# Will this change to a Trainium2 kernel pass its check?

The kernel runs 3 model parts in a row (w2v, aftf, olmo1) on the 8 cores of one Trainium2 chip. It is written with Tile and Bass and kept as a source tree under src/, which a build step joins into one file. The check builds it, runs it in the instruction-level simulator with the race detector on, and compares the outputs with a reference. The source before the change passes.

## The change

~~~diff
--- a/src/schedule.py
+++ b/src/schedule.py
@@ -45,7 +45,7 @@
         project.norm(K, A)
         project.columns(K, A)
         gather(K, "hA_d", "hA_s")
-        attend.steps(K, both, 5, rest)
+        attend.steps(K, both, 6, rest)
         tables.load(K, ACTF.Gelu_apprx_tanh)
         olmo1_load.cast(K)
         mlp.run(K, A, range(4), range(4), dve=False, loads=olmo1_load.gate_up(K, "up_h1") + aftf_load.early(K) + olmo1_load.gate_up(K, "gate_l0"))
@@ -55,7 +55,7 @@
         project.bias(K, A)
         mlp.run(K, A, downs=range(4, 8), dve=False)
         pA = scatter(K, "pA_d1", "pA_s1", later=True)
-        attend.steps(K, both, 6, rest, loads={4: aftf_load.late(K, 0)})
+        attend.steps(K, both, 4, rest, loads={2: aftf_load.late(K, 0)})
         pA()
     with exchange.round_of(K, 6, "mixB_d", "x1_d", "hB_d", "mix2_d", "h2_d0", "h2_d1"):
         scatter(K, "mixB_d", "mixB_s")
--- a/src/w2v/attend.py
+++ b/src/w2v/attend.py
@@ -28,12 +28,20 @@
         return not after or after[:2] != self.todo[i][:2]
     def at(self, i):
         return self.todo[i] if 0 <= i < len(self.todo) else None
+    def lag(self, j):
+        return 3 if self.todo[j] and self.todo[j][0].name == "A" else 2
+    def due(self, done, more):
+        while len(done) < len(self.todo) and len(done) <= self.i - self.lag(len(done)) - more:
+            yield len(done), self.todo[len(done)]
     def step(self, rest=None):
         K, s, i, n = self.K, self.s, self.i, len(self.todo)
-        if self.at(i - 4):
-            self.copied.append(copy(K, s, self.todo[i - 4], i - 4, *self.flipped[i - 4]))
-        elif 0 <= i - 4 < n:
-            self.copied.append(self.copied[-1])
+        mixes = []
+        for j, unit in self.due(self.copied, 1):
+            self.copied.append(copy(K, s, unit, j, *self.flipped[j]) if unit else self.copied[-1])
+            late = unit and unit[0].name == "B" and unit[1] == 0
+            mixes += [j] * (self.ends(j) and not late)
+        if self.ends(i - 4) and self.todo[i - 4][0].name == "B" and self.todo[i - 4][1] == 0:
+            mixes.append(i - 4)
         if rest:
             rest.go(s, i, 0)
         if self.at(i):
@@ -42,19 +50,17 @@
             self.exps.append(self.exps[-1])
         if rest:
             rest.go(s, i, 1)
-        if self.at(i - 3):
-            self.flipped.append(flip(K, s, i - 3, FLIPS[(i - 3) % 2], self.scaled[i - 3], self.copied[-2:-1]))
-        elif 0 <= i - 3 < n:
-            self.flipped.append((self.flipped[-1][0], FLIPS[(i - 3) % 2]))
+        for j, unit in self.due(self.flipped, 0):
+            bank = FLIPS[j % 2]
+            self.flipped.append(flip(K, s, j, bank, self.scaled[j], self.copied[max(j - 2, 0) : j - 1]) if unit else (self.flipped[-1][0], bank))
         if rest:
             rest.go(s, i, 2)
         if self.at(i - 1):
             self.scaled.append(scale(K, s, i - 1, self.exps[i - 1]))
         elif 0 <= i - 1 < n:
             self.scaled.append(self.scaled[-1])
-        for j, late in ((i - 5, True), (i - 4, False)):
-            if self.ends(j) and (self.todo[j][0].name == "B" and self.todo[j][1] == 0) == late:
-                self.mixed.append(mix(K, s, *self.todo[j][:2], self.copied[-2:], self.mixed[-1:]))
+        for j in mixes:
+            self.mixed.append(mix(K, s, *self.todo[j][:2], self.copied[-2:], self.mixed[-1:]))
         self.i += 1
 def weigh(K, s, unit, i, pair_free, p_free):
     nc, a = K.nc, K.A
@@ -124,5 +130,6 @@
             attend.step(rest)
             if i in loads:
                 K.stream.put(K, s, loads[i], (s.pe, s.pe.n))
-    assert len(attend.copied) == len(attend.flipped) or attend.flipped[-1][1] in kept, "the transposes of a paused unit would be lost"
+    waiting = [bank for unit, (_, bank) in list(zip(attend.todo, attend.flipped))[len(attend.copied) :] if unit]
+    assert all(bank in kept for bank in waiting), "the transposes of a paused unit would be lost"
 
--- a/src/w2v/qkv.py
+++ b/src/w2v/qkv.py
@@ -39,7 +39,7 @@
     return cols.rearrange("p (i two) -> p i two", two=2)[:, :, odd]
 class Rest:
     CHUNKS = {2: (2, 1), 3: (2, 1), 4: (2, 1), 5: (2, 1), 8: (1, 1), 9: (1, 0), 12: (0, 1), 13: (0, 1), 14: (0, 1)}
-    WARM = {0: 3, 1: 7, 6: 2, 7: 2, 19: 4, 20: 3, 21: 3, 22: 3, 23: 2}
+    WARM = {0: 3, 1: 7, 6: 2, 7: 2, 20: 4, 21: 3, 22: 3, 23: 2}
     NEEDS = (5, 10, 11, 15)
     def __init__(self, K, loads):
         self.K, self.h0, self.h1, self.marks, self.loads = K, K.A["h0_0"], K.A["h0_1"], [], loads
~~~

## Review

The question is how src/w2v/attend.py builds its pipeline of weigh, scale, flip, copy and mix.

~~~text
$ cat -n src/w2v/attend.py | sed -n '1,80p'
1	from src.common.section import section
2	from src.common.types import ACTF, ALU, AX
3	from src.w2v.config import BLOCK
4	from src.w2v.load import BV
5	def units(g, b):
6	    q0, n = g.spans[b]
7	    return [(g, b, e, q0 + 128 * i, 128 * i) for i in range(n // 128) for e in range(2)] + [(g, b, None, q0 + n - 64, n - 64)]
8	def pieces(g, b):
9	    q, end = g.spans[b][0], sum(g.spans[b])
10	    while q < end:
11	        stop = min(end, (q // 256 + 1) * 256)
12	        yield q - g.spans[b][0], q // 256, q % 256 // 32, (stop - q) // 32
13	        q = stop
14	FLIPS = (4, 6)
15	BREAK = 2
16	class Attend:
17	    def __init__(self, K, groups):
18	        self.K, self.s, self.i = K, None, 0
19	        first, second = ([u for b in range(2) for u in units(g, b)] for g in groups)
20	        self.todo = first + [None] * BREAK + second
21	        self.exps, self.scaled, self.flipped, self.copied, self.mixed = [], [], [], [], []
22	    def into(self, s):
23	        self.s = s
24	    def ends(self, i):
25	        if not 0 <= i < len(self.todo) or not self.todo[i]:
26	            return False
27	        after = self.todo[i + 1] if i + 1 < len(self.todo) else None
28	        return not after or after[:2] != self.todo[i][:2]
29	    def at(self, i):
30	        return self.todo[i] if 0 <= i < len(self.todo) else None
31	    def step(self, rest=None):
32	        K, s, i, n = self.K, self.s, self.i, len(self.todo)
33	        if self.at(i - 4):
34	            self.copied.append(copy(K, s, self.todo[i - 4], i - 4, *self.flipped[i - 4]))
35	        elif 0 <= i - 4 < n:
36	            self.copied.append(self.copied[-1])
37	        if rest:
38	            rest.go(s, i, 0)
39	        if self.at(i):
40	            self.exps.append(weigh(K, s, self.todo[i], i, self.exps[-2:-1], [m for m, _ in self.flipped[i - 4 : i - 3]]))
41	        elif i < n:
42	            self.exps.append(self.exps[-1])
43	        if rest:
44	            rest.go(s, i, 1)
45	        if self.at(i - 3):
46	            self.flipped.append(flip(K, s, i - 3, FLIPS[(i - 3) % 2], self.scaled[i - 3], self.copied[-2:-1]))
47	        elif 0 <= i - 3 < n:
48	            self.flipped.append((self.flipped[-1][0], FLIPS[(i - 3) % 2]))
49	        if rest:
50	            rest.go(s, i, 2)
51	        if self.at(i - 1):
52	            self.scaled.append(scale(K, s, i - 1, self.exps[i - 1]))
53	        elif 0 <= i - 1 < n:
54	            self.scaled.append(self.scaled[-1])
55	        for j, late in ((i - 5, True), (i - 4, False)):
56	            if self.ends(j) and (self.todo[j][0].name == "B" and self.todo[j][1] == 0) == late:
57	                self.mixed.append(mix(K, s, *self.todo[j][:2], self.copied[-2:], self.mixed[-1:]))
58	        self.i += 1
59	def weigh(K, s, unit, i, pair_free, p_free):
60	    nc, a = K.nc, K.A
61	    g, b, e, q0, _ = unit
62	    q, pair, p, att = a["q" + g.name], a.pair[i % 2], a[f"p{i % 4}"], a["att1"]
63	    st = att[:, i, :]
64	    s.pe.wait(*pair_free)
65	    for half in range(2):
66	        c = BLOCK * b + 320 * half
67	        for e1 in (0, 1) if e is None else (e,):
68	            rows, kT = slice(64 * e1, 64 * e1 + 64), a[f"kT{e1}"]
69	            out, cols = (pair[rows, half, 0:320], slice(q0, q0 + 64)) if e is None else (pair[:, half, 0:320], slice(q0, q0 + 128))
70	            step = nc.tensor.matmul(out, lhsT=q[:, cols], rhs=kT[:, c : c + 320], start=True, stop=True)
71	    s.dve.wait(s.pe.tick(step))
72	    top = s.dve.tick(nc.vector.tensor_reduce(out=st[:, 0:1], in_=pair[:, :, 0:320], axis=AX.XY, op=ALU.max, negate=True))
73	    s.act.wait(top, *p_free)
74	    out = p[:, :].rearrange("p (h c) -> p h c", h=2)
75	    s.last(s.pe, q, a["kT0"], a["kT1"])
76	    s.last(s.act, pair, att, p)
77	    return s.act.tick(nc.scalar.activation(out=out, in_=pair[:, :, 0:320], func=ACTF.Exp, bias=st[:, 0:1], scale=1.0, accum_out=st[:, 1:2]))
78	def scale(K, s, i, ready):
79	    nc, p, att = K.nc, K.A[f"p{i % 4}"], K.A["att1"]
80	    st = att[:, i, :]
~~~

Lines 40, 62 and 79 show p indexed by i % 4, freed by a slice flipped[i - 4 : i - 3]; line 46 gives flip one copied predecessor. What do flip, copy, mix and the driver steps write and wait on?

~~~text
$ cat -n src/w2v/attend.py | sed -n '78,135p'
78	def scale(K, s, i, ready):
79	    nc, p, att = K.nc, K.A[f"p{i % 4}"], K.A["att1"]
80	    st = att[:, i, :]
81	    s.dve.wait(ready)
82	    s.dve.wait(s.dve.tick(nc.vector.reciprocal(st[:, 2:3], st[:, 1:2])))
83	    s.last(s.dve, p, att)
84	    return s.dve.tick(nc.vector.tensor_scalar(out=p[:, :], in0=p[:, :], scalar1=st[:, 2:3], scalar2=None, op0=ALU.mult))
85	def flip(K, s, i, bank, ready, bank_free):
86	    nc, p, ps = K.nc, K.A[f"p{i % 4}"], K.A.half(bank)
87	    s.pe.wait(ready, *bank_free)
88	    for r in range(5):
89	        step = nc.tensor.transpose(ps[:, 128 * r : 128 * r + 128], p[:, 128 * r : 128 * r + 128], K.A["ident"][:, :])
90	    s.last(s.pe, p, K.A["ident"], K.A.pair[bank // 2])
91	    return s.pe.tick(step), bank
92	def copy(K, s, unit, i, ready, bank):
93	    nc, a = K.nc, K.A
94	    _, b, e, _, c = unit
95	    cols = a.half(bank)[:, 0:640].rearrange("p (r t) -> p r t", r=5)
96	    clock, put = (s.dve, nc.vector.tensor_copy) if i % 4 == 3 else (s.act, nc.scalar.copy)
97	    clock.wait(ready)
98	    for e1 in (0, 1) if e is None else (e,):
99	        pT, n = a[f"pT{2 * b + e1}"], 64 if e is None else 128
100	        step = put(pT[:, :, c : c + n], cols[:, :, 64 * e1 : 64 * e1 + 64] if e is None else cols)
101	        s.last(clock, pT, a.pair[bank // 2])
102	    return clock.tick(step)
103	def mix(K, s, g, b, ready, bank_free):
104	    nc, a, n = K.nc, K.A, g.spans[b][1]
105	    out, mixed = a.bank(5)[:, 0:n], a[f"mix{g.name}_s"]
106	    s.pe.wait(*ready, *bank_free)
107	    for r in range(5):
108	        for e in range(2):
109	            rows, pT = slice(64 * e, 64 * e + 64), a[f"pT{2 * b + e}"]
110	            step = nc.tensor.matmul(out[rows, :], lhsT=a["v"][:, 5 * b + r, rows], rhs=pT[:, r, 0:n], start=r == 0, stop=r == 4)
111	            s.last(s.pe, pT, a["v"])
112	    s.dve.wait(s.pe.tick(step))
113	    for c, h, s0, ns in pieces(g, b):
114	        dst, src = mixed[:, s0 : s0 + ns, 32 * h : 32 * h + 32], out[:, c : c + 32 * ns].rearrange("p (s i) -> p s i", i=32)
115	        step = nc.vector.tensor_scalar(out=dst, in0=src, scalar1=a["vec1"][:, BV : BV + 1], scalar2=None, op0=ALU.add)
116	    s.last(s.dve, mixed, a["vec1"], a.pair[2])
117	    return s.dve.tick(step)
118	def steps(K, attend, n, rest=None, kept=FLIPS[:1], head=None, loads={}):
119	    with section(K, f"attend{attend.i}") as s:
120	        if head:
121	            head(s)
122	        attend.into(s)
123	        for i in range(n):
124	            attend.step(rest)
125	            if i in loads:
126	                K.stream.put(K, s, loads[i], (s.pe, s.pe.n))
127	    assert len(attend.copied) == len(attend.flipped) or attend.flipped[-1][1] in kept, "the transposes of a paused unit would be lost"
~~~

What does the schedule place between the attend.steps sections, and which kept banks does each step call name?

~~~text
$ cat -n src/schedule.py | sed -n '1,80p'
1	from src.aftf import enter, mix, near
2	from src.aftf import groups as aftf_groups
3	from src.aftf import load as aftf_load
4	from src.aftf import plan as aftf_plan
5	from src.common import arena, consts, exchange, finish, mlp, project, stores, tables, warm
6	from src.common.context import Kernel
7	from src.common.types import ACTF
8	from src.olmo1 import down, gateup
9	from src.olmo1 import enter as olmo1_enter
10	from src.olmo1 import fold as olmo1_fold
11	from src.olmo1 import load as olmo1_load
12	from src.olmo1 import plan as olmo1_plan
13	from src.w2v import attend, load, qkv
14	from src.w2v import enter as w2v_enter
15	from src.w2v import config as w2v
16	from src.w2v import plan as w2v_plan
17	from src.w2v.groups import GROUP
18	PLAN = {**consts.PLAN, **w2v_plan.PLAN, **aftf_plan.PLAN, **olmo1_plan.PLAN}
19	def run(tc, ins, outs):
20	    nc = tc.nc
21	    with nc.sbuf_tensor("arena", [128, arena.SIZE // 4], arena.F32) as slab:
22	        K = Kernel(tc, ins, outs, arena.Arena(nc, slab, PLAN))
23	        with tc.manual_schedule():
24	            stages(K)
25	def stages(K):
26	    a, load_ = K.A, K.stream.issue
27	    A, B, (C, D), P = GROUP["A"], GROUP["B"], aftf_groups.STRIPES, aftf_groups.PROJECT
28	    load_(K, "first", load.first(K))
29	    load.entered(K)
30	    consts.make(K)
31	    qkv.zeros(K)
32	    load_(K, "late_rows", load.late_rows(K) + aftf_load.rows(K))
33	    K.read_rank()
34	    with exchange.round_of(K, 5, "h0_1", "mixA_d", "hA_d", "pA_d0", "pA_d1"):
35	        w2v_enter.rows_first(K)
36	        gather(K, "h0_1", "h0_s")
37	        both = attend.Attend(K, (w2v.A, w2v.B))
38	        rest = qkv.Rest(K, load.project(K) + load.kept(K) + load.up(K) + load.down(K) + load.after(K) + aftf_load.positions(K) + aftf_load.after(K) + olmo1_load.vectors(K))
39	        attend.steps(K, both, 12, rest, head=lambda s: w2v_enter.tiles(K, s))
40	        scatter(K, "mixA_d", "mixA_s")
41	        attend.steps(K, both, 3, rest, kept=attend.FLIPS, loads={0: olmo1_load.gate_up(K, "up_l0", "up_h0", "up_l1")})
42	        project.matmuls(K, A)
43	        project.statistics(K, A)
44	        aftf_load.columns(K)
45	        project.norm(K, A)
46	        project.columns(K, A)
47	        gather(K, "hA_d", "hA_s")
48	        attend.steps(K, both, 5, rest)
49	        tables.load(K, ACTF.Gelu_apprx_tanh)
50	        olmo1_load.cast(K)
51	        mlp.run(K, A, range(4), range(4), dve=False, loads=olmo1_load.gate_up(K, "up_h1") + aftf_load.early(K) + olmo1_load.gate_up(K, "gate_l0"))
52	        olmo1_fold.run(K, "up", 0)
53	        olmo1_fold.run(K, "up", 1)
54	        scatter(K, "pA_d0", "pA_s0")
55	        project.bias(K, A)
56	        mlp.run(K, A, downs=range(4, 8), dve=False)
57	        pA = scatter(K, "pA_d1", "pA_s1", later=True)
58	        attend.steps(K, both, 6, rest, loads={4: aftf_load.late(K, 0)})
59	        pA()
60	    with exchange.round_of(K, 6, "mixB_d", "x1_d", "hB_d", "mix2_d", "h2_d0", "h2_d1"):
61	        scatter(K, "mixB_d", "mixB_s")
62	        finish.run(K, A, ("stg2", 0))
63	        enter.run(K, a["yA"])
64	        project.columns(K, aftf_groups.ENTER)
65	        x1 = gather(K, "x1_d", "x1_s", later=True)
66	        enter.residual(K, a["yA"])
67	        project.matmuls(K, B)
68	        near.weigh(K)
69	        project.statistics(K, B)
70	        near.flip(K)
71	        project.norm(K, B)
72	        project.columns(K, B)
73	        x1()
74	        gather(K, "hB_d", "hB_s")
75	        project.bias(K, B)
76	        mix.run(K, olmo1_load.gate_up(K, "gate_h0"))
77	        scatter(K, "mix2_d", "mix2_s")
78	        olmo1_fold.run(K, "gate", 0)
79	        tables.load(K, ACTF.Gelu_apprx_tanh)
80	        mlp.run(K, B, (0, 1), loads=aftf_load.late(K, 1))
~~~

The change edits WARM in src/w2v/qkv.py. What does Rest.go issue at each step and phase, and which banks does it use?

~~~text
$ cat -n src/w2v/qkv.py | sed -n '1,80p'
1	from src.common import warm
2	from src.common.types import ACTF, ALU
3	from src.w2v.config import BLOCK
4	from src.w2v.load import BK, BQ
5	def features(K, ps, w, cols):
6	    for k in range(8):
7	        step = K.nc.tensor.matmul(ps, lhsT=K.A[w][:, k, :], rhs=cols(k), start=k == 0, stop=k == 7)
8	    return step
9	def values(K, ps, cols):
10	    for k in range(8):
11	        step = K.nc.tensor.matmul(ps, lhsT=cols(k), rhs=K.A["wv1"][:, k, :], start=k == 0, stop=k == 7)
12	    return step
13	def zeros(K):
14	    for e in range(2):
15	        K.nc.gpsimd.memset(K.A[f"kT{e}"][64 - 64 * e : 128 - 64 * e, :], 0.0)
16	def keys(K, s, clock, c, n, ps, full):
17	    nc = K.nc
18	    clock.wait(full)
19	    for e in range(2):
20	        kT, rows = K.A[f"kT{e}"], slice(64 * e, 64 * e + 64)
21	        out, bias = kT[rows, c : c + n], K.A["vec0"][rows, BK : BK + 1]
22	        if clock is s.act:
23	            step = nc.scalar.activation(out=out, in_=ps[rows, :], func=ACTF.Identity, bias=bias)
24	        else:
25	            step = nc.vector.tensor_scalar(out=out, in0=ps[rows, :], scalar1=bias, scalar2=None, op0=ALU.add)
26	        s.last(clock, kT, K.A["vec0"])
27	    return clock.tick(step)
28	def queries(K, s, g, c, n, ps, full):
29	    q, b = K.A["q" + g], K.A["vec0"][:, BQ : BQ + 1]
30	    s.dve.wait(full)
31	    s.last(s.dve, q, K.A["vec0"])
32	    return s.dve.tick(K.nc.vector.tensor_scalar(out=q[:, c : c + n], in0=ps, scalar1=b, scalar2=0.125, op0=ALU.add, op1=ALU.mult))
33	def valued(K, s, clock, t, n, ps, full):
34	    clock.wait(full)
35	    s.last(clock, K.A["v"])
36	    copy = K.nc.scalar.copy if clock is s.act else K.nc.vector.tensor_copy
37	    return clock.tick(copy(K.A["v"][:, t : t + n, :], ps.rearrange("p (t f) -> p t f", f=128)))
38	def parity(cols, odd):
39	    return cols.rearrange("p (i two) -> p i two", two=2)[:, :, odd]
40	class Rest:
41	    CHUNKS = {2: (2, 1), 3: (2, 1), 4: (2, 1), 5: (2, 1), 8: (1, 1), 9: (1, 0), 12: (0, 1), 13: (0, 1), 14: (0, 1)}
42	    WARM = {0: 3, 1: 7, 6: 2, 7: 2, 19: 4, 20: 3, 21: 3, 22: 3, 23: 2}
43	    NEEDS = (5, 10, 11, 15)
44	    def __init__(self, K, loads):
45	        self.K, self.h0, self.h1, self.marks, self.loads = K, K.A["h0_0"], K.A["h0_1"], [], loads
46	        self.free = {5: [], 7: []}
47	        self.pieces = self.all()
48	    def go(self, s, i, place):
49	        K, self.s = self.K, s
50	        n = self.CHUNKS.get(i, (0, 0))[place] if place < 2 else 0
51	        for _ in range(n):
52	            next(self.pieces)
53	        if not place and i in self.NEEDS:
54	            s.pe.wait(*self.marks)
55	        if place == 2 and i in self.WARM:
56	            bank = 7 if i > 5 else 5
57	            s.pe.wait(*self.free[bank])
58	            warm.matmuls(K, K.A.bank(bank), self.WARM[i])
59	            s.last(s.pe, K.A["ident"], K.A.pair[bank // 2])
60	    def project(self, bank, cols, w, tokens, by, block=1):
61	        ps = self.K.A.bank(bank)[:, cols]
62	        self.s.pe.wait(*self.free[bank])
63	        for k in range(8):
64	            step = self.K.nc.tensor.matmul(ps, lhsT=self.K.A[w][:, k, :], rhs=tokens(k), start=k == 0, stop=k == 7)
65	            if k < 7 and k % by == by - 1:
66	                yield
67	        self.full = self.s.pe.tick(step)
68	        self.s.last(self.s.pe, self.K.A[w], self.K.A[f"h0_{block}"])
69	    def ready(self, bank, mark):
70	        self.free[bank] = [mark]
71	        self.s.last(mark[0], self.K.A.pair[bank // 2])
72	        self.marks.append(mark)
73	    def all(self):
74	        K, h0, h1 = self.K, self.h0, self.h1
75	        first, rest = (lambda k: h1[:, :, 80 * k : 80 * k + 64]), (lambda k: h1[:, :, 80 * k + 64 : 80 * k + 80])
76	        five, seven = K.A.bank(5), K.A.bank(7)
77	        yield from self.project(7, slice(0, 512), "wk1", first, 2)
78	        K.stream.put(K, self.s, self.loads, self.full)
79	        self.ready(7, keys(K, self.s, self.s.act, BLOCK, 512, seven, self.full))
80	        yield
~~~

Flip and copy use half(bank) with banks 4 and 6, mix uses bank 5, Rest uses 5 and 7. Old step totals 12+3+5+6, new 12+3+6+4. Nothing printed so far gives the spans of groups A and B that set the unit list at attend.py line 7. What spans does the configuration hold?

~~~text
$ cat -n src/w2v/config.py | sed -n '1,60p'
1	from dataclasses import dataclass
2	from concourse import bass
3	D, HEADS, HD, HID = 1024, 16, 64, 4096
4	BLOCK, BLOCKS, TOKENS = 640, 2, 1280
5	EPS = 1e-5
6	@dataclass(frozen=True)
7	class Group:
8	    name: str
9	    stripes: tuple
10	    spans: tuple
11	    @property
12	    def tokens(self):
13	        return 256 * len(self.stripes)
14	    @property
15	    def mine(self):
16	        return 32 * len(self.stripes)
17	A = Group("A", ((1, 2), (513, 2)), ((0, 320), (320, 192)))
18	B = Group("B", ((0, 2), (512, 2), (1024, 1)), ((0, 320), (320, 448)))
19	def rows(ap, first, step, start, n):
20	    if step == 1:
21	        return ap[bass.ds(start + first, n), :]
22	    return ap.rearrange("(n two) d -> n two d", two=2)[bass.ds(start + first // 2, n), first % 2, :]
~~~

How does src/common/section.py implement wait, tick and last between sections?

~~~text
$ cat -n src/common/section.py | sed -n '1,80p'
1	from contextlib import contextmanager
2	ENGINES = ("tensor", "scalar", "vector", "gpsimd")
3	def whole(t):
4	    return t[tuple(slice(None) for _ in t.shape)]
5	class Clock:
6	    def __init__(self, section, engine, sem):
7	        self.section, self.engine, self.sem, self.n, self.seen = section, engine, sem, 0, {}
8	    def tick(self, step):
9	        step.then_inc(self.sem, 1)
10	        self.n += 1
11	        return self, self.n
12	    def wait(self, *marks):
13	        for clock, n in marks:
14	            if clock.section is self.section and self.seen.get(clock, 0) < n:
15	                self.seen[clock] = n
16	                self.engine.wait_ge(clock.sem, n)
17	class Section:
18	    def __init__(self, nc, sems, done):
19	        self.done, self.at_end, self.loads = done, {}, {}
20	        self.sp = Clock(self, nc.sync, None)
21	        self.clocks = [Clock(self, getattr(nc, e), sem) for e, sem in zip(ENGINES, sems)]
22	        self.pe, self.act, self.dve, self.pool = self.clocks
23	    def free(self, mark, *tensors):
24	        self.done.setdefault((mark[0].sem, mark[1]), []).extend(map(whole, tensors))
25	    def last(self, clock, *tensors):
26	        for t in tensors:
27	            self.at_end[clock, t.name] = t
28	    def close(self):
29	        for (clock, _), t in self.at_end.items():
30	            self.free((clock, clock.n), t)
31	        for c in self.clocks:
32	            if c.n:
33	                self.done.setdefault((c.sem, c.n), [])
34	@contextmanager
35	def section(K, name):
36	    done = {}
37	    with K.nc.named_scope(name), K.tc.tile_critical(name=name, done=done):
38	        s = Section(K.nc, K.sems, done)
39	        yield s
40	        s.close()
~~~

Spans give units 0-7 for A, None at 8 and 9, and 10-21 for B. At step 11 the new rule appends copies 7 and 8, so mix's copied[-2:] is twice copy 7 (DVE), losing copy 6 (ACT) on pT3. A second hazard: unit 12 pauses in bank 4 after step 14. Which banks do other src files use?

~~~text
$ grep -rnE '\.bank\(|\.half\(|\.pair\[' src
src/olmo1/down.py:8:            ps = a.bank(2 * half + ch % 2)
src/olmo1/down.py:18:            s.free(clock.tick(copy(dst, ps.rearrange("p (n s t) -> p n s t", n=2, s=8))), out, a.pair[half])
src/olmo1/down.py:21:    ps = a.half(6)[:, 0:256]
src/olmo1/down.py:28:        s.last(s.act, a["y1T"], a.pair[3])
src/olmo1/down.py:34:        ps = a.bank(4)[:, 0 : 32 * tiles]
src/olmo1/down.py:43:            rows = a.half(6 + n0 // 8)[0:32, 0 : 128 * min(8, tiles - n0)]
src/olmo1/down.py:49:        s.last(s.dve, yT, a.pair[2])
src/olmo1/down.py:50:        s.last(s.act, y, a.pair[3])
src/olmo1/gateup.py:9:            ps, sg = a.pair[j], a[f"sg{j}"]
src/olmo1/gateup.py:24:            s.free(done, a.pair[j], sg)
src/olmo1/enter.py:19:            ps = a.half(4 + half)
src/olmo1/enter.py:25:            s.free(clock.tick(step), z3, a.pair[2])
src/common/warm.py:9:        s.pe.tick(matmuls(K, K.A.bank(7), n))
src/common/warm.py:10:        s.last(s.pe, K.A["ident"], K.A.pair[3])
src/common/arena.py:27:        return self.pair[i // 2][:, i % 2, :]
src/common/arena.py:29:        return self.pair[i // 2][:, i % 2, :].bitcast(BF16)
src/common/mlp.py:12:        return self.K.A.bank(6 + (self.i - 1) % 2)[:, 0:n]
src/common/mlp.py:28:            s.last(s.act, hid, a[p.vec], a.pair[3])
src/common/mlp.py:46:            s.last(e, out, a.pair[3])
src/common/project.py:9:            ps, cols = a.bank(bank)[0:T, :], slice(512 * half, 512 * half + 512)
src/common/project.py:17:            s.free(s.pe.tick(mm), a.pair[bank // 2])
src/common/project.py:24:            ps, cols = a.bank(bank), slice(512 * half, 512 * half + 512)
src/common/project.py:26:            s.last(s.dve, a.pair[bank // 2])
src/common/project.py:47:            ps, chunks = a.half(p.banks[half]), (range(5), range(5, 8))[half]
src/common/project.py:63:            s.last(clock, h, vec, a.pair[p.banks[half] // 2])
src/common/finish.py:10:            ps = a.bank(h)[:, 0 : 4 * T]
src/common/finish.py:16:            s.last(e, parts[h], a.pair[0])
src/common/finish.py:18:            ps, cols = a.half(2 + h)[rows, 0:512], slice(512 * h, 512 * h + 512)
src/common/finish.py:31:        s.last(s.dve, x, y, a.pair[1])
src/aftf/mix.py:8:    ps = a.bank(bank)
src/aftf/mix.py:25:        out, near = K.A.bank(bank)[:, 128 * r : 512], K.A["nearT"][:, columns(r)]
src/aftf/mix.py:41:        he = flip(K, s, a.half(3)[:, 0:512], heT, heN, heavy, s.dve, nc.vector.tensor_copy)
src/aftf/mix.py:42:        hv = flip(K, s, a.half(0)[:, 0:512], hvT, hvN, both, s.act, nc.scalar.copy)
src/aftf/mix.py:45:        part = s.dve.tick(nc.vector.reciprocal(rden[:, :], a.bank(4)))
src/aftf/mix.py:56:            step = nc.vector.tensor_tensor(out=dst[:, h], in0=two(rden), in1=two(a.bank(5)), op=ALU.mult)
src/aftf/mix.py:59:        s.last(s.dve, heT, hvT, sig, heN, hvN, rden, a["mix2_s"], vec, m, *a.pair[0:3])
src/aftf/mix.py:60:        s.last(s.act, heT, hvN, sig, vec, m, a["warm"], a["power"], a.pair[0], a.pair[1])
src/aftf/near.py:24:            ps = a.half(6 + r % 2)
src/aftf/near.py:31:        s.last(s.act, nearT, a.pair[3])
src/aftf/load.py:12:        ps, c = a.bank(5)[:, 0:39], ROWS[0]["b_k"]
(71 lines in all)
~~~

project.matmuls and its neighbours run between steps 14 and 15, and src/common/project.py takes halves and banks from its plan object. Does src/w2v/groups.py give group A bank 4, where unit 12 now waits across the pause?

~~~text
$ cat -n src/w2v/groups.py | sed -n '1,20p'
1	from types import SimpleNamespace
2	from src.w2v.config import A, B, EPS
3	from src.w2v.load import BM, BUP, GM
4	def names(g, banks):
5	    n = g.name
6	    return SimpleNamespace(
7	        T=g.mine, mix=f"mix{n}_d", w=("wo1",), bias_row="bo1", halves=((0, 2), (6, 7))["AB".index(n)], xb=f"x{n}b", x="x" + n, z="zg", h=f"h{n}_s", scratch="stg1", row="AB".index(n), vec="vec1", gain=GM, bias=BM, eps=EPS,
8	        after="bd1", banks=banks, hd=f"h{n}_d", wup="wup1", hid="hid" + n, bup=BUP, wdn="wdn1", ps=f"p{n}_s", pd=f"p{n}_d", y="y" + n, at=0,
9	    )
10	GROUP = {"A": names(A, (5, 7)), "B": names(B, (4, 5))}
~~~

Group A columns use banks 5 and 7, so unit 12 in bank 4 stays clear, though bank 5 shares its pair; mlp.run uses 6 and 7 beside unit 18 in bank 4. Where do the docs mention the race detector?

~~~text
$ grep -rnE 'race detect|RaceCondition|race-detect|detect_race' docs
(library or docs, not printed)
~~~

Copy 6 on ACT is the suspect; a wait issued by another helper on PE could cover it. Which lines in src/ make the tensor engine wait?

~~~text
$ grep -rnE 'pe\.wait|wait_ge' src
src/olmo1/down.py:41:        s.pe.wait(s.dve.tick(nc.vector.tensor_copy(yT[:, :], ps)))
src/common/section.py:16:                self.engine.wait_ge(clock.sem, n)
src/common/stream.py:13:                K.nc.sync.wait_ge(sem, n)
src/common/mlp.py:10:        self.s.pe.wait(*self.emptied[-2:-1] if self.i > 1 else ())
src/common/mlp.py:35:    s.pe.wait(*banks.emptied[-2 * len(chunks(T)) : -len(chunks(T))])
src/common/mlp.py:40:                s.pe.wait(*ready if k == 3 else ())
src/common/finish.py:19:            s.pe.wait(summed[h])
src/aftf/mix.py:16:    s.pe.wait(ready)
src/aftf/mix.py:23:    s.pe.wait(ready)
src/aftf/near.py:25:            s.pe.wait(*emptied[r - 2 : r - 1])
src/w2v/enter.py:39:        s.pe.wait(late)
src/w2v/enter.py:70:    s.pe.wait(more, taken, asked)
src/w2v/enter.py:90:    s.pe.wait(*ready)
src/w2v/enter.py:109:    s.pe.wait(ready)
src/w2v/enter.py:122:    s.pe.wait(*ready)
src/w2v/enter.py:129:    s.pe.wait(*free)
src/w2v/enter.py:135:    s.pe.wait(*free)
src/w2v/attend.py:64:    s.pe.wait(*pair_free)
src/w2v/attend.py:87:    s.pe.wait(ready, *bank_free)
src/w2v/attend.py:106:    s.pe.wait(*ready, *bank_free)
src/w2v/qkv.py:54:            s.pe.wait(*self.marks)
src/w2v/qkv.py:57:            s.pe.wait(*self.free[bank])
src/w2v/qkv.py:62:        self.s.pe.wait(*self.free[bank])
src/w2v/qkv.py:94:        s.pe.wait(*self.free[5], *self.free[7])
~~~

The pe.wait list shows no extra cover for copy 6. What does the tile page say of waits inside a critical section?

~~~text
$ grep -rnE tile_critical docs/trainium-docs/programming-models/02-tile.md
(library or docs, not printed)
~~~

The tile page says raw sections get no internal waits, so copy 6 stays unguarded. What does the check report for the changed kernel?

## Verdict

1. The change shortens the lag of None and B units: flips come two steps after weigh and copies three steps after it.
2. Units 0-7 are A, 8-9 None, 10-21 B. At step 11 due() now appends copy 7 and, for None unit 8, that mark again. The mix of A, block 1 also runs at step 11.
3. Before, copied[-2:] was copies 6 (ACT) and 7 (DVE, 7 % 4 == 3). Now it is copy 7 twice, so PE waits on DVE alone.
4. Copy 6 writes pT3 on ACT in step 10. Other PE waits do not cover it: flip 7 waits copied[5]; weigh 11 waits exps[9], which is exps[7]; Rest adds no piece at steps 10 and 11, so the marks it waits for there are older. The DVE tick of copy 7 precedes scale(10), which waits for exps[10]. Attend.py line 110 reads pT3 unordered. This is the weightiest risk and it should fire: the tile page says Tile adds no waits between the instructions of a section's body.
5. Paused flips: unit 12 and unit 18 wait in bank 4. Between them group A uses banks 0, 2, 5, 7, the aftf columns bank 5, mlp.run banks 6 and 7: closed.
6. Mixes of B at steps 18 and 24 wait for copies 14, 15 and 20, 21; flip 21 waits copy 19: closed.

Forecast: data race.

## The check

~~~text
tile_stack_w2v_aftf_olmo1.py: 39 modules, 1456 lines
E   concourse.bass_interp.WorkerRaceCondition: Worker process crashed during simulation: 1 (exit code 1), 2 (exit code 1), 3 (exit code 1), 4 (exit code 1), 5 (exit code 1), 6 (exit code 1), 7 (exit code 1), 8 (exit code 1)
E   Worker 1 raised bass_rust.RaceCondition: Single-core race (core 0)
E   READ(timed_kernel/pT3_125) without proper synchronization with prior op WRITE(timed_kernel/pT3_125) which is Activation instruction #51, but this READ is only synchronized with Activation instructions through #50.
E   Prior Instruction I-951 : ACT TensorCopy wait:S[steps_tensor]>=43 out=[dt.bfloat16@timed_kernel/pT3_125_set:[[2240, 128], [448, 5], [1, 128]]] in=[dt.bfloat16@pair2_set:[[2048, 128], [1, 640]]]  update:S[steps_scalar]++1 layer=timed_kernel/attend0
E   Current Instruction I-981 :  PE Matmult out=[dt.float32@pair2_set+66048:[[1024, 64], [1, 192]]] in=[dt.bfloat16@timed_kernel/pT3_125_set:[[2240, 128], [1, 192]], dt.bfloat16@timed_kernel/v_117_set+704:[[1280, 128], [1, 64]]] start_tensor_calc=True stop_tensor_calc=False tile_size=(128, 64) tile_position=(0, 64)  layer=timed_kernel/attend0
E   Prior WRITE AP: PhysicalAccessPattern(ap=[[2240, 128], [448, 5], [1, 128]], offset=0, dtype=dt.bfloat16, dynamic_ap_info=None, memref='timed_kernel/pT3_125', memsetref='timed_kernel/pT3_125_set', shape_register=None, bass_ap=None)
E   Current READ AP: PhysicalAccessPattern(ap=[[2240, 128], [1, 192]], offset=0, dtype=dt.bfloat16, dynamic_ap_info=None, memref='timed_kernel/pT3_125', memsetref='timed_kernel/pT3_125_set', shape_register=None, bass_ap=None)
E   Shadow view of prior WRITE:629
E   Shadow view of current READ:640
E   Prior Instruction Traceback:
E     File "test_sim_stack_w2v_aftf_olmo1.py", line 1161, in test_tile_stack_w2v_aftf_olmo1
E       _rtest()
E     File "test_sim_stack_w2v_aftf_olmo1.py", line 867, in test_tile_stack_w2v_aftf_olmo1
E       _ret = tile_stack_w2v_aftf_olmo1_kernel(tc, ins, outs)
E     File "src/main.py:6, in tile_stack_w2v_aftf_olmo1_kernel
E       schedule__run(tc, ins, outs)
E     File "src/schedule.py:24, in schedule__run
E       schedule__stages(K)
E     File "src/schedule.py:39, in schedule__stages
E       w2v_attend__steps(K, both, 12, rest, head=lambda s: w2v_enter__tiles(K, s))
E     File "src/w2v/attend.py:130, in w2v_attend__steps
E       attend.step(rest)
E     File "src/w2v/attend.py:40, in step
E       self.copied.append(w2v_attend__copy(K, s, unit, j, *self.flipped[j]) if unit else self.copied[-1])
E     File "src/w2v/attend.py:106, in w2v_attend__copy
E       step = put(pT[:, :, c : c + n], cols[:, :, 64 * e1 : 64 * e1 + 64] if e is None else cols)
E   Current Instruction Traceback:
E     File "test_sim_stack_w2v_aftf_olmo1.py", line 1161, in test_tile_stack_w2v_aftf_olmo1
E       _rtest()
E     File "test_sim_stack_w2v_aftf_olmo1.py", line 867, in test_tile_stack_w2v_aftf_olmo1
E       _ret = tile_stack_w2v_aftf_olmo1_kernel(tc, ins, outs)
E     File "src/main.py:6, in tile_stack_w2v_aftf_olmo1_kernel
E       schedule__run(tc, ins, outs)
E     File "src/schedule.py:24, in schedule__run
E       schedule__stages(K)
E     File "src/schedule.py:39, in schedule__stages
E       w2v_attend__steps(K, both, 12, rest, head=lambda s: w2v_enter__tiles(K, s))
E     File "src/w2v/attend.py:130, in w2v_attend__steps
E       attend.step(rest)
E     File "src/w2v/attend.py:63, in step
...
E     File "src/w2v/attend.py:116, in w2v_attend__mix
E       step = nc.tensor.matmul(out[rows, :], lhsT=a["v"][:, 5 * b + r, rows], rhs=pT[:, r, 0:n], start=r == 0, stop=r == 4)
E   caused by RuntimeError: in instruction I-981: OpDebugInfo(OpDebugInfoData { op_name: None, tensorizer_id: None, filename: Some("tile_stack_w2v_aftf_olmo1.py"), lineno: Some(969), bass_funcname: Some("w2v_attend__mix"), kernel_name: Some("test_tile_stack_w2v_aftf_olmo1:timed_kernel/attend0"), 
E   (The other workers' errors are in this exception's `raised`, and on stderr.)
1 failed
~~~

## Finding the cause

The check reports a data race: the PE matmul I-981 of mix reads pT3 without waiting for ACT copy number 51, I-951. How do the lines of the changed step that call mix stand in src/w2v/attend.py?

~~~text
$ cat -n src/w2v/attend.py | sed -n '29,66p'
29	    def at(self, i):
30	        return self.todo[i] if 0 <= i < len(self.todo) else None
31	    def lag(self, j):
32	        return 3 if self.todo[j] and self.todo[j][0].name == "A" else 2
33	    def due(self, done, more):
34	        while len(done) < len(self.todo) and len(done) <= self.i - self.lag(len(done)) - more:
35	            yield len(done), self.todo[len(done)]
36	    def step(self, rest=None):
37	        K, s, i, n = self.K, self.s, self.i, len(self.todo)
38	        mixes = []
39	        for j, unit in self.due(self.copied, 1):
40	            self.copied.append(copy(K, s, unit, j, *self.flipped[j]) if unit else self.copied[-1])
41	            late = unit and unit[0].name == "B" and unit[1] == 0
42	            mixes += [j] * (self.ends(j) and not late)
43	        if self.ends(i - 4) and self.todo[i - 4][0].name == "B" and self.todo[i - 4][1] == 0:
44	            mixes.append(i - 4)
45	        if rest:
46	            rest.go(s, i, 0)
47	        if self.at(i):
48	            self.exps.append(weigh(K, s, self.todo[i], i, self.exps[-2:-1], [m for m, _ in self.flipped[i - 4 : i - 3]]))
49	        elif i < n:
50	            self.exps.append(self.exps[-1])
51	        if rest:
52	            rest.go(s, i, 1)
53	        for j, unit in self.due(self.flipped, 0):
54	            bank = FLIPS[j % 2]
55	            self.flipped.append(flip(K, s, j, bank, self.scaled[j], self.copied[max(j - 2, 0) : j - 1]) if unit else (self.flipped[-1][0], bank))
56	        if rest:
57	            rest.go(s, i, 2)
58	        if self.at(i - 1):
59	            self.scaled.append(scale(K, s, i - 1, self.exps[i - 1]))
60	        elif 0 <= i - 1 < n:
61	            self.scaled.append(self.scaled[-1])
62	        for j in mixes:
63	            self.mixed.append(mix(K, s, *self.todo[j][:2], self.copied[-2:], self.mixed[-1:]))
64	        self.i += 1
65	def weigh(K, s, unit, i, pair_free, p_free):
66	    nc, a = K.nc, K.A
~~~

Line 63 of src/w2v/attend.py still passes copied[-2:], and line 40 can append the same mark again for a None unit, in the same step after copy 7. The list holds one mark for each unit, so indexing by unit is possible. Does a mix that waits for the copies of units j - 1 and j pass?

The message names the PE matmul I-981 of mix, which reads pT3 in attend0 while the ACT copy I-951 writes it. PE is synchronized with ACT through instruction 50, and the copy is 51. At step 11, the due() loop at lines 39-42 appends copy 7 on DVE and then the same mark for None unit 8, because lag() is 3 for A but 2 for None. Line 63 takes copied[-2:] at the end of that step, so both entries are copy 7, and the wait on ACT copy 6, which writes pT3, is gone. The shorter lag for the break set this off: the last two entries are no longer units j - 1 and j.

~~~diff
--- a/src/w2v/attend.py
+++ b/src/w2v/attend.py
@@ -60,7 +60,7 @@
         elif 0 <= i - 1 < n:
             self.scaled.append(self.scaled[-1])
         for j in mixes:
-            self.mixed.append(mix(K, s, *self.todo[j][:2], self.copied[-2:], self.mixed[-1:]))
+            self.mixed.append(mix(K, s, *self.todo[j][:2], self.copied[j - 1 : j + 1], self.mixed[-1:]))
         self.i += 1
 def weigh(K, s, unit, i, pair_free, p_free):
     nc, a = K.nc, K.A
~~~

The check likely passes. Mix of unit 7 waits for copies 6 and 7 again. Units 4 and 21 keep their pairs, and unit 14 waits for copies 13 and 14, both on ACT; the DVE copy 11 lies in the section before, which likely orders it.

~~~text
tile_stack_w2v_aftf_olmo1.py: 39 modules, 1456 lines
Relative error of output 0 in the simulator: 3.680e-03
Relative error of output 1 in the simulator: 4.888e-03
Relative error of output 2 in the simulator: 5.939e-03
1 passed
~~~

## Why

In src/w2v/attend.py the changed step 11 appends copy 7 and then, because the lag of a None unit is 2 and that of an A unit 3, the same mark again for unit 8. The mix of group A, block 1, takes copied[-2:] and receives the DVE mark of copy 7 twice. The wait for copy 6 on ACT, which writes pT3, is lost. The check raised RaceCondition: PE matmul I-981 read pT3 while synchronized with ACT through instruction 50; the write was 51. The passing version differs from the failing one by copied[j - 1 : j + 1] alone, which also gives the mix of unit 14 other marks. In these runs the mix of A, block 1, held when its marks were those of copies 6 and 7, and failed when both were that of copy 7.

Read before the verdict: src/w2v/attend.py:1-80, src/w2v/attend.py:78-135, src/schedule.py:1-80, src/w2v/qkv.py:1-80, src/w2v/config.py:1-60, src/common/section.py:1-80, src/w2v/groups.py:1-20.
